# Will this change to a Trainium2 kernel pass its check?

The kernel runs 3 model parts in a row (gemma1b, dsv2, olmo1) on the 8 cores of one Trainium2 chip. It is written with Tile and Bass and kept as a source tree under src/, which a build step joins into one file. The check builds it, runs it in the instruction-level simulator with the race detector on, and compares the outputs with a reference. The source before the change passes.

## The change

~~~diff
--- a/src/olmo1/config.py
+++ b/src/olmo1/config.py
@@ -1,4 +1,4 @@
 BATCH, D, PAIRS = 48, 2048, 96
 SCALE = 0.088388348
-CHUNK = 16
+CHUNK, PLACES = 16, 4
 
--- a/src/olmo1/inputs.py
+++ b/src/olmo1/inputs.py
@@ -1,8 +1,8 @@
 from src.common.stream import tiles
-from src.olmo1.config import CHUNK
+from src.olmo1.config import CHUNK, PLACES
 def load_keys(k, chunk, after):
     h, b = divmod(CHUNK * chunk, 48)
-    k.m["keys", chunk] = k.stream.load(k.sb["o_keys"][:, chunk % 2], k.ins["olmo1_k_past"][b : b + CHUNK, h, :, :].rearrange("b s e -> s b e"), after)
+    k.m["keys", chunk] = k.stream.load(k.sb["o_keys"][:, chunk % PLACES], k.ins["olmo1_k_past"][b : b + CHUNK, h, :, :].rearrange("b s e -> s b e"), after)
 def load_projection(k, i, k0, k1, after):
     out, name = k.sb["o_w"][:, k0:k1, 256 * i : 256 * i + 256], "qkv"[i]
     k.m.setdefault(("o_w", i), []).append(k.stream.load(out, tiles(k.ins[f"olmo1_w_{name}"], k0, k1), after))
--- a/src/olmo1/keys.py
+++ b/src/olmo1/keys.py
@@ -1,10 +1,10 @@
 from src.common.ops import act_copy, copy, turn
-from src.olmo1.config import CHUNK
+from src.olmo1.config import CHUNK, PLACES
 def turn_half(k, chunk, part, bank, on_act):
     sb = k.sb
     k.pe.wait(k.m["keys", chunk], k.banks.free[bank])
     for i in range(8):
-        t = turn(k, k.banks.turn(bank, 128, 128, 128 * i), sb["o_keys"][:, chunk % 2, 8 * part + i, :], k.c["ident"], mark=i == 7)
+        t = turn(k, k.banks.turn(bank, 128, 128, 128 * i), sb["o_keys"][:, chunk % PLACES, 8 * part + i, :], k.c["ident"], mark=i == 7)
     k.m["keys read", chunk] = t
     pair = CHUNK * chunk + 8 * part
     out, src = sb["o_kT"][:, pair : pair + 8, :].rearrange("p a s -> p (a s)"), k.banks.turn(bank, 128, 1024)
--- a/src/olmo1/plan.py
+++ b/src/olmo1/plan.py
@@ -3,7 +3,7 @@
     row = k.sb.row
     row("B", 0, ("o_kT", [128, 96, 128], BF), ("o_w", [128, 16, 768], BF))
     row("B", 24576 + 8192, ("y2_all", [48, 8, 256], BF))
-    row("C", 0, ("o_keys", [128, 2, 16, 128], BF))
+    row("C", 0, ("o_keys", [128, 4, 16, 128], BF))
     at = row("C", 0, ("o_v0", [128, 64, 128], BF), ("y1T", [128, 8, 2, 48], BF), ("o_c", [128, 16, 48], BF), ("o_sq", [128, 16, 48], BF),
              ("o_mix", [128, 8, 2, 48], BF))
     assert at <= 22656
--- a/src/schedule.py
+++ b/src/schedule.py
@@ -91,9 +91,7 @@
     d_inputs.load_tiles(k, "w_lift", 0, 4)
     d_inputs.load_tiles(k, "w_o", 0, 16)
     d_inputs.pad(k, done)
-    for name, tiles in (("gate", (0, 4, 8, 12)), ("up", (0, 4))):
-        for k0 in tiles:
-            d_inputs.load_up(k, name, k0, k0 + 4, done)
+    d_inputs.load_up(k, "gate", 0, 4, done)
 UP = ((0, 2), (1, 3))
 def gemma1b_down(k, g, banks=(0, 1, 2)):
     for c in range(3):
@@ -113,13 +111,12 @@
     act_tables.use(k, "exp")
     gemma1b_down(k, 1, (7, 4, 5))
     fold.fold_lift(k)
-    late(0), late(1)
+    late(0), late(1), late(2)
     finish.start(k, 0, 7)
-    late(2)
+    late(3)
     finish.end(k, 0, 4)
-    late(3)
+    late(4)
     finish.send(k, 0, 5)
-    late(4)
     finish.start(k, 1, 6)
     late(5)
     finish.end(k, 1, 7)
@@ -144,8 +141,12 @@
 def turn_keys(k, banks, *halves):
     for n in halves:
         o_keys.turn_half(k, n // 2, n % 2, banks[n % 2], n % 2 == 1)
-        if n % 2 and n // 2 < 4:
-            o_inputs.load_keys(k, n // 2 + 2, k.m["keys read", n // 2])
+def stream_for_mlp(k):
+    for name, first in (("gate", 4), ("up", 0)):
+        for k0 in range(first, 16, 4):
+            d_inputs.load_up(k, name, k0, k0 + 4, k.m["yr", 0])
+    d_inputs.load_down(k, k.m["folded"])
+    k.m["kT free"] = k.m["up done", 2]
 def dsv2_attention(k):
     project.latents(k, 0, 4)
     project.rotate_keys(k, 0, 3)
@@ -156,15 +157,13 @@
     project.rotate_keys(k, 1, 3)
     queries(k, 1, (5, 6, 7))
     finish.rows(k, 1, (0, 1))
-    for k0 in (8, 12):
-        d_inputs.load_up(k, "up", k0, k0 + 4, k.m["kvT", 1])
-    d_inputs.load_down(k, k.m["folded"])
-    k.m["kT free"] = k.m["up done", 2]
     lift_half(k, 0, (4, 5, 2, 3))
     d_attend.scores(k, 0, 0, 6)
     d_attend.scores(k, 0, 1, 7)
     d_attend.softmax(k, 0, (6, 7))
     lift_half(k, 1, (4, 5, 0, 1))
+    for chunk, free in ((0, k.m["query", 1, 1]), (1, k.m["query", 1, 1]), (2, [k.m["kn", 1, 1], k.m["d_v", 1]])):
+        o_inputs.load_keys(k, chunk, free)
     d_attend.turn_probs(k, 0, 0, 2)
     d_attend.turn_probs(k, 0, 1, 3)
     d_attend.mix(k, 0, 0, 6)
@@ -172,6 +171,7 @@
     d_attend.scores(k, 1, 0, 4)
     d_attend.scores(k, 1, 1, 5)
     d_attend.softmax(k, 1, (4, 5))
+    turn_keys(k, (0, 1), 0)
     finish.start(k, 2, 0)
     finish.end(k, 2, 1)
     d_attend.turn_probs(k, 1, 0, 2)
@@ -179,27 +179,26 @@
     d_attend.mix(k, 1, 0, 6)
     d_attend.mix(k, 1, 1, 7)
     finish.rows(k, 2, (0, 1))
-    for c in (0, 1):
-        o_inputs.load_keys(k, c, [k.m["query", 1, 1], k.m["down", 2]])
-    warm(k, 6, 2)
+    turn_keys(k, (2, 3), 1, 2, 3)
     d_out.w_o(k, 0, 4)
     d_out.residual(k, 0, 4)
-    turn_keys(k, (6, 7), 0)
+    turn_keys(k, (6, 7), 4)
     d_out.send(k, 0, 0)
     d_out.w_o(k, 1, 5)
+    for chunk in (3, 4, 5):
+        o_inputs.load_keys(k, chunk, k.m["d_out", 1] if chunk == 3 else k.m["keys read", chunk - 4])
     d_out.residual(k, 1, 5)
-    turn_keys(k, (6, 7), 1)
+    turn_keys(k, (6, 7), 5)
     d_out.send(k, 1, 1)
-    turn_keys(k, (6, 7), 2, 3)
+    turn_keys(k, (6, 7), 6, 7)
     o_project.prepare(k)
     d_mlp.zero_rows(k)
 def stream_for_olmo1(k):
     for i in range(3):
         for k0 in (0, 8):
-            o_inputs.load_projection(k, i, k0, k0 + 8, k.m["xg", 0] if i + k0 == 0 else ())
-    free = [k.m["d_out", 1], k.m["xg", 1]]
+            o_inputs.load_projection(k, i, k0, k0 + 8, ())
     for part in (2, 3, 4):
-        o_inputs.load_values(k, part, free)
+        o_inputs.load_values(k, part, k.m["keys read", part] if part < 4 else k.m["y0_rows", 2].read)
 def dsv2_mlp_and_olmo1(k):
     up = lambda g, j: d_mlp.up_tile(k, g, j, UP[j % 2])
     def down(g, *quads, banks=(0, 1, 2, 3)):
@@ -212,14 +211,16 @@
     d_mlp.act(k, 0)
     up(1, 0)
     down(0, 0, 1, 2, 3, banks=(4, 5, 6, 7))
-    turn_keys(k, (4, 5), 4, 5)
+    turn_keys(k, (4, 5), 8, 9)
     up(1, 1)
-    turn_keys(k, (4, 5), 6, 7)
+    turn_keys(k, (4, 5), 10, 11)
     up(1, 2)
     d_mlp.finish(k, 0, 6)
     o_project.send(k)
     up(1, 3)
-    turn_keys(k, (4, 5), 8, 9)
+    for part in (0, 1):
+        o_inputs.load_values(k, part, k.m["keys read", part + 4])
+    o_inputs.load_wo(k, k.m["y1b", 0])
     up(1, 4)
     up(1, 5)
     d_mlp.act(k, 1)
@@ -232,14 +233,9 @@
         o_project.project(k, i, 5)
     o_project.token_scales(k, 4)
     down(1, 2, 3)
-    turn_keys(k, (6, 7), 10)
+    o_inputs.load_values(k, 5, k.m["d_y", 1].read)
     o_project.rotate(k, 4, 5)
-    turn_keys(k, (6, 7), 11)
     up(2, 1)
-    for part in (0, 1):
-        o_inputs.load_values(k, part, k.m["keys read", 5])
-    o_inputs.load_wo(k, k.m["y1b", 0])
-    o_inputs.load_values(k, 5, k.m["d_y", 1].read)
     o_attend.scores(k, 0, 96, 4)
     up(2, 2)
     o_attend.turn_scores(k, 4, 5, 6)
@@ -266,6 +262,7 @@
     gemma1b_out(k)
     stream_for_dsv2(k)
     gemma1b_mlp(k)
+    stream_for_mlp(k)
     dsv2_attention(k)
     stream_for_olmo1(k)
     dsv2_mlp_and_olmo1(k)
~~~

## Review

The diff widens o_keys from two to four places in row C and issues key loads before the dsv2 attention has ended. This look reads the hunk in src/olmo1/plan.py and its continuation: at what offsets do o_keys and the tiles after it lie in row C, and which tiles share the row?

~~~text
$ cat -n src/olmo1/plan.py | sed -n '1,60p'
1	from src.common.kit import BF, F32
2	def place(k):
3	    row = k.sb.row
4	    row("B", 0, ("o_kT", [128, 96, 128], BF), ("o_w", [128, 16, 768], BF))
5	    row("B", 24576 + 8192, ("y2_all", [48, 8, 256], BF))
6	    row("C", 0, ("o_keys", [128, 2, 16, 128], BF))
7	    at = row("C", 0, ("o_v0", [128, 64, 128], BF), ("y1T", [128, 8, 2, 48], BF), ("o_c", [128, 16, 48], BF), ("o_sq", [128, 16, 48], BF),
8	             ("o_mix", [128, 8, 2, 48], BF))
9	    assert at <= 22656
10	    row("D", 36864, ("o_v1", [128, 16, 128], BF))
11	    at = row("D", 46272, ("o_v2", [128, 16, 128], BF), ("o_wo", [128, 16, 256], BF))
12	    assert at == 58560
13	    at = row("D", 40960, ("o_e", [96, 128], F32), ("o_p", [96, 128], BF), ("o_pT", [128, 96], BF), ("o_qk", [128, 4, 48], BF),
14	             ("o_vT", [128, 96], F32), ("o_q", [128, 96], BF), ("o_qxk", [128, 96], F32))
15	    assert at <= 43712
16	    row("D", 25600, ("o_cg", [128, 16, 48], BF))
17	    row("D", 31232, ("o_s", [128, 96], F32))
~~~

The lines answer the placement: o_keys begins at C 0, and 4*16*128*2 = 16384 bytes make it as long as o_v0 at C 0; o_w follows o_kT in row B. From these row calls, which other tiles are placed in rows B, C and D across the tree?

~~~text
$ grep -rnE 'row\(|^ +\("[a-z]' src
src/olmo1/plan.py:4:    row("B", 0, ("o_kT", [128, 96, 128], BF), ("o_w", [128, 16, 768], BF))
src/olmo1/plan.py:5:    row("B", 24576 + 8192, ("y2_all", [48, 8, 256], BF))
src/olmo1/plan.py:6:    row("C", 0, ("o_keys", [128, 2, 16, 128], BF))
src/olmo1/plan.py:7:    at = row("C", 0, ("o_v0", [128, 64, 128], BF), ("y1T", [128, 8, 2, 48], BF), ("o_c", [128, 16, 48], BF), ("o_sq", [128, 16, 48], BF),
src/olmo1/plan.py:8:             ("o_mix", [128, 8, 2, 48], BF))
src/olmo1/plan.py:10:    row("D", 36864, ("o_v1", [128, 16, 128], BF))
src/olmo1/plan.py:11:    at = row("D", 46272, ("o_v2", [128, 16, 128], BF), ("o_wo", [128, 16, 256], BF))
src/olmo1/plan.py:13:    at = row("D", 40960, ("o_e", [96, 128], F32), ("o_p", [96, 128], BF), ("o_pT", [128, 96], BF), ("o_qk", [128, 4, 48], BF),
src/olmo1/plan.py:14:             ("o_vT", [128, 96], F32), ("o_q", [128, 96], BF), ("o_qxk", [128, 96], F32))
src/olmo1/plan.py:16:    row("D", 25600, ("o_cg", [128, 16, 48], BF))
src/olmo1/plan.py:17:    row("D", 31232, ("o_s", [128, 96], F32))
src/main.py:30:    nc.sync.dma_start(out=outs[1][0:128, :], in_=row("y1_all0"))
src/main.py:31:    nc.sync.dma_start(out=outs[2][:, :], in_=row("y2_all"))
src/main.py:32:    nc.sync.dma_start(out=outs[1][128:256, :], in_=row("y1_all1"))
src/gemma1b/plan.py:6:    row("A", 0, ("x_tok", [128, 3, 1152], BF), ("xT", [128, 9, 384], BF), ("w_k", [128, 9, 256], BF), ("w_v", [128, 9, 256], BF),
src/gemma1b/plan.py:7:        ("w_q", [128, 9, 256], BF), ("w_o", [128, 8, 1152], BF))
src/gemma1b/plan.py:8:    row("B", 0, ("w_gate", [128, KT * FF + PAD], BF), ("w_up", [128, KT * FF + PAD], BF), ("w_down", [128, 7, 1152], BF))
src/gemma1b/plan.py:9:    row("C", 22656, ("junk", [128, 3, 1152], BF), ("x48", [48, 1152], BF))
src/gemma1b/plan.py:10:    at = row("D", 0, ("mask", [128, 2, 384], BF), ("cos", [128, 3, 128], BF), ("sin", [128, 3, 128], BF), ("head_gains", [1, 512], BF),
src/gemma1b/plan.py:11:             ("ck", [128, 3, 256], F32), ("sk", [128, 3, 256], F32), ("cq", [128, 2, 256], F32), ("sq", [128, 2, 256], F32),
src/gemma1b/plan.py:12:             ("kT", [128, 2, 384], BF), ("qT", [128, 2, 192], BF), ("v", [128, 3, 256], BF), ("t1", [128, 2, 256], F32),
src/gemma1b/plan.py:13:             ("t2", [128, 2, 256], F32), ("kr", [128, 2, 256], BF), ("prob", [128, 2, 384], F32), ("probn", [128, 2, 384], BF),
src/gemma1b/plan.py:14:             ("probT", [128, 3, 192], BF))
src/gemma1b/plan.py:15:    at = row("D", at, ("mix_src", [128, 8, 2, 24], BF), ("mix", [128, 8, 2, 24], BF), ("cos_q", [128, 2, 128], BF), ("sin_q", [128, 2, 128], BF))
src/gemma1b/plan.py:17:    at = row("D", 32768, ("xo", [128, KT, OWN], BF), ("x1", [128, KT, OWN], F32))
src/gemma1b/plan.py:19:        at = row("D", at, (f"nsq{slot}", [128, KT, EACH], BF), (f"yg{slot}", [128, KT, EACH], F32), (f"x1g{slot}", [128, KT, EACH], F32))
src/gemma1b/plan.py:21:        at = row("D", at, (f"h_src{g}", [128, KT, EACH], BF), (f"yr_src{g}", [128, KT + 2, EACH], BF))
src/gemma1b/plan.py:22:    at = row("D", at, ("y0_tok", [16, 1152], BF))
src/gemma1b/plan.py:25:        row("D", BLOCK * g, (f"hT{g}", [128, 8, KT, EACH], BF), (f"hid{g}", [128, 7, 128], BF), (f"y_src{g}", [128, 8, KT, EACH], BF),
src/gemma1b/plan.py:27:    row("D", BLOCK * 2 + 2304 + 1792, ("gate2", [128, 7, 128], BF))
src/gemma1b/plan.py:28:    row("D", BLOCK * GROUPS, ("act1", [128, 2, 128], BF))
src/common/arena.py:27:    def row(self, zone, at, *items):
src/dsv2/plan.py:5:    row("C", 0, ("d_wq", [128, 9, 384], BF), ("d_wkv", [128, 9, 192], BF), ("d_lift", [128, 4, 512], BF), ("d_wo", [128, 16, 256], BF),
src/dsv2/plan.py:6:        ("d_down", [128, 6, 2048], BF))
src/dsv2/plan.py:7:    row("C", 27264, ("d_wq_raw", [128, 16, 384], BF), ("d_wkv_raw", [128, 16, 192], BF))
src/dsv2/plan.py:8:    row("A", 0, ("d_gate", [128, 16 * FF + PAD], BF), ("d_up", [128, 16 * FF + PAD], BF))
src/dsv2/plan.py:9:    at = row("D", 43712, *((f"yr{h}", [128, 8, 11, 16], BF) for h in (0, 1)),
src/dsv2/plan.py:12:    at = row("D", at, ("qn", [128, 2, 256], BF), ("q_raw", [128, 256], BF), ("q_rot", [128, 256], BF), ("d_t1", [128, 128], F32),
src/dsv2/plan.py:13:        ("d_t2", [128, 128], F32), ("d_cosT", [128, 256], BF), ("d_sinT", [128, 256], BF), ("d_mix_src", [128, 2, 128], BF),
src/dsv2/plan.py:14:        ("k_rot", [128, 256], BF), ("kn", [128, 2, 256], BF), ("fold", [128, 384], F32))
(53 lines in all)
~~~

The grep answers for the rows it printed, 40 of 53: in C, d_wq to d_wo end at 6912, 10368, 14464 and 22656, so places 2 and 3 now reach d_lift and d_wo; gate and up lie in A, and yr0 and yr1 in D. This look reads schedule.py, named by the diff: what is the exact order around stream_for_dsv2, gemma1b_mlp and its finish calls, and what are late and done?

~~~text
$ cat -n src/schedule.py | sed -n '64,143p'
64	    qkv.project(k, "v", 2)
65	    inputs.load_up(k, "w_up", 6, 9, k.pe.last)
66	    attend.scores(k, 0, 2)
67	    qkv.turn_rotated(k, "q", 1, 0)
68	    attend.scores(k, 1, 3)
69	    attend.softmax(k, (2, 3))
70	    qkv.values(k, 2)
71	    turn_x.own_x(k, 6)
72	    inputs.load_down(k, 0, 2, k.pe.last)
73	    attend.turn_probs(k, 0, 4)
74	    attend.turn_probs(k, 1, 5)
75	    attend.mix(k, 7)
76	def gemma1b_out(k):
77	    consts.turn_gains(k, 6)
78	    fold.turn_tables(k, 7)
79	    warm(k, 8, 5)
80	    d_inputs.load_kv(k, [k.m["mix"], k.m["kr", "q", 1], k.m["xo"]])
81	    d_inputs.load_tiles(k, "w_q", 0, 4)
82	    out.w_o(k, 0)
83	    for g in range(3):
84	        out.residual(k, g, (1, 6, 7)[g], 0)
85	    act_tables.use(k, "gelu")
86	def stream_for_dsv2(k):
87	    done = [k.m["x1", 2], k.m["y_attn"]]
88	    d_inputs.load_tiles(k, "w_q", 4, 10, k.m["hT", 0])
89	    inputs.load_down(k, 2, 7)
90	    d_inputs.load_tiles(k, "w_q", 10, 16)
91	    d_inputs.load_tiles(k, "w_lift", 0, 4)
92	    d_inputs.load_tiles(k, "w_o", 0, 16)
93	    d_inputs.pad(k, done)
94	    for name, tiles in (("gate", (0, 4, 8, 12)), ("up", (0, 4))):
95	        for k0 in tiles:
96	            d_inputs.load_up(k, name, k0, k0 + 4, done)
97	UP = ((0, 2), (1, 3))
98	def gemma1b_down(k, g, banks=(0, 1, 2)):
99	    for c in range(3):
100	        mlp.down_part(k, g, c, banks[c], c == 1)
101	def gemma1b_mlp(k):
102	    up = lambda g, j: mlp.up_tile(k, g, j, UP[j % 2])
103	    late = lambda j: mlp.late_tile(k, 2, j, UP[j % 2])
104	    for j in range(7):
105	        up(0, j)
106	        for i in {1: (0, 1), 2: (2, 3), 3: (4, 5), 4: (6, 7), 5: (8,)}.get(j, ()):
107	            fold.fold_tile(k, "wkv", i)
108	    for j in range(7):
109	        up(1, j)
110	        if j > 1:
111	            fold.fold_tile(k, "wq", 2 * j - 4), fold.fold_tile(k, "wq", min(2 * j - 3, 8))
112	    gemma1b_down(k, 0, (4, 5, 6))
113	    act_tables.use(k, "exp")
114	    gemma1b_down(k, 1, (7, 4, 5))
115	    fold.fold_lift(k)
116	    late(0), late(1)
117	    finish.start(k, 0, 7)
118	    late(2)
119	    finish.end(k, 0, 4)
120	    late(3)
121	    finish.send(k, 0, 5)
122	    late(4)
123	    finish.start(k, 1, 6)
124	    late(5)
125	    finish.end(k, 1, 7)
126	    late(6)
127	    finish.send(k, 1, 4)
128	    act_tables.use(k, "gelu")
129	    mlp.late_act(k, 2)
130	    act_tables.use(k, "exp")
131	def queries(k, g, banks):
132	    for part, bank in zip((2, 0, 1), banks):
133	        project.query_tile(k, g, part, bank)
134	    project.rotate_queries(k, g, banks[0])
135	def lift_half(k, g, banks):
136	    a, b, c, d = banks
137	    lift.latent_squares(k, g)
138	    lift.keys(k, g, 0, a)
139	    lift.keys(k, g, 1, b)
140	    lift.latent_scales(k, g, c)
141	    lift.values(k, g, d)
142	    lift.scale_keys(k, g, 0, a)
143	    lift.scale_keys(k, g, 1, b)
~~~

The row grep showed gemma1b tiles xo, x1, nsq, yg, x1g, h_src, yr_src in D from 32768, the last five in loops whose ranges were not printed. Following those rows and the reordered finish and late calls of the diff: how many slots has each tile, and at which offsets of D do they lie?

~~~text
$ cat -n src/gemma1b/plan.py | sed -n '1,40p'
1	from src.common.kit import BF, F32
2	from src.gemma1b.config import EACH, FF, GROUPS, KT, OWN, PAD
3	BLOCK = 8704
4	def place(k):
5	    row = k.sb.row
6	    row("A", 0, ("x_tok", [128, 3, 1152], BF), ("xT", [128, 9, 384], BF), ("w_k", [128, 9, 256], BF), ("w_v", [128, 9, 256], BF),
7	        ("w_q", [128, 9, 256], BF), ("w_o", [128, 8, 1152], BF))
8	    row("B", 0, ("w_gate", [128, KT * FF + PAD], BF), ("w_up", [128, KT * FF + PAD], BF), ("w_down", [128, 7, 1152], BF))
9	    row("C", 22656, ("junk", [128, 3, 1152], BF), ("x48", [48, 1152], BF))
10	    at = row("D", 0, ("mask", [128, 2, 384], BF), ("cos", [128, 3, 128], BF), ("sin", [128, 3, 128], BF), ("head_gains", [1, 512], BF),
11	             ("ck", [128, 3, 256], F32), ("sk", [128, 3, 256], F32), ("cq", [128, 2, 256], F32), ("sq", [128, 2, 256], F32),
12	             ("kT", [128, 2, 384], BF), ("qT", [128, 2, 192], BF), ("v", [128, 3, 256], BF), ("t1", [128, 2, 256], F32),
13	             ("t2", [128, 2, 256], F32), ("kr", [128, 2, 256], BF), ("prob", [128, 2, 384], F32), ("probn", [128, 2, 384], BF),
14	             ("probT", [128, 3, 192], BF))
15	    at = row("D", at, ("mix_src", [128, 8, 2, 24], BF), ("mix", [128, 8, 2, 24], BF), ("cos_q", [128, 2, 128], BF), ("sin_q", [128, 2, 128], BF))
16	    assert at <= 32768
17	    at = row("D", 32768, ("xo", [128, KT, OWN], BF), ("x1", [128, KT, OWN], F32))
18	    for slot in (0, 1):
19	        at = row("D", at, (f"nsq{slot}", [128, KT, EACH], BF), (f"yg{slot}", [128, KT, EACH], F32), (f"x1g{slot}", [128, KT, EACH], F32))
20	    for g in range(GROUPS):
21	        at = row("D", at, (f"h_src{g}", [128, KT, EACH], BF), (f"yr_src{g}", [128, KT + 2, EACH], BF))
22	    at = row("D", at, ("y0_tok", [16, 1152], BF))
23	    assert at <= 43712
24	    for g in range(GROUPS):
25	        row("D", BLOCK * g, (f"hT{g}", [128, 8, KT, EACH], BF), (f"hid{g}", [128, 7, 128], BF), (f"y_src{g}", [128, 8, KT, EACH], BF),
26	            (f"y_dst{g}", [128, 8, KT, EACH], BF))
27	    row("D", BLOCK * 2 + 2304 + 1792, ("gate2", [128, 7, 128], BF))
28	    row("D", BLOCK * GROUPS, ("act1", [128, 2, 128], BF))
~~~

In the new order late(2) precedes finish.start(k, 0, 7), and in gemma1b/plan.py xo, x1, two slots, the h_src and yr_src pairs and y0_tok follow one another from D 32768, with o_v1 at D 36864. Following the finish calls and y0_rows of the diff: which engine reads y0_tok and yr_src last, and what does y0_rows 2 read guarantee to the part-4 load?

~~~text
$ cat -n src/gemma1b/finish.py | sed -n '1,70p'
1	from src.common.kit import ALU, F32, I32
2	from src.common.norms import squares, token_scale
3	from src.common.ops import act_copy, tt, turn
4	from src.gemma1b.config import EACH, KT
5	from src.gemma1b.mlp import total
6	from src.gemma1b.out import norm_end, norm_start, own
7	def start(k, g, bank):
8	    y, ready = total(k, g, bank)
9	    k.banks.free[bank] = norm_start(k, g, y, ready, k.g["g_m2"])
10	def y0_of(k, g):
11	    return k.sb[f"yr_src{g}"][:, 0:9, :]
12	def end(k, g, bank):
13	    sb, y = k.sb, y0_of(k, g)
14	    a = norm_end(k, g, bank)
15	    k.dve.wait(a)
16	    k.m["y0b", g] = k.m["norm free", g % 2] = tt(k.dve, y, sb[f"yg{g % 2}"][:], sb["x1"][:, :, own(g)], ALU.add)
17	    if g < 2:
18	        k.m["y0 sq", g] = squares(k, y, k.m["y0b", g], sb[f"nsq{g % 2}"][:])
19	def send(k, g, bank):
20	    sb, src = k.sb, k.sb[f"yr_src{g}"]
21	    ones = [sb["twos"][:] if kt < 7 else sb["ones"][:] for kt in range(KT)]
22	    ready = [k.m["y0 sq", g], k.m["twos"]]
23	    scale = src.bitcast(F32)[:].rearrange("p a b -> p (a b)")[:, 72:88]
24	    a = k.m["norm free", g % 2] = token_scale(k, sb[f"nsq{g % 2}"][:], ready, scale, 2048, bank, ones)
25	    k.m["yr", g] = k.exchange.gather(sb[f"yr{g}"].bitcast(I32)[:].rearrange("p r a b -> p r (a b)"), src.bitcast(I32)[:].rearrange("p a b -> p (a b)"),
26	                                      "R p f -> S p R f", after=[a, k.m["y0b", g]])
27	def rows(k, g, banks):
28	    sb, done, before = k.sb, [], k.m.get("y0 read")
29	    k.pe.wait(k.m["y0b", g])
30	    for b, k0, k1 in ((banks[0], 0, 5), (banks[1], 5, 9)):
31	        k.pe.wait(k.banks.free[b])
32	        for kt in range(k0, k1):
33	            t = turn(k, k.banks.turn(b, EACH, 128, 128 * (kt - k0)), y0_of(k, g)[:, kt, :], k.c["ident"], mark=kt == k1 - 1)
34	        k.act.wait(t, before)
35	        e = k.banks.free[b] = act_copy(k, sb["y0_tok"][:, 128 * k0 : 128 * k1], k.banks.turn(b, EACH, 128 * (k1 - k0)))
36	        done.append(e)
37	    k.m["y0_rows", g] = k.exchange.gather(k.out_rows[g][:, :, :], sb["y0_tok"][:], "R p f -> S R p f", after=done)
38	    k.m["y0 read"] = k.m["y0_rows", g].read
~~~

The diff passes waits to load_keys, load_values and load_wo, and an empty one to load_projection. This look reads src/olmo1/inputs.py, where those live: to which queue does each go, which bytes does each part of the values fill, and which waits are added to the ones passed?

~~~text
$ cat -n src/olmo1/inputs.py | sed -n '1,40p'
1	from src.common.stream import tiles
2	from src.olmo1.config import CHUNK
3	def load_keys(k, chunk, after):
4	    h, b = divmod(CHUNK * chunk, 48)
5	    k.m["keys", chunk] = k.stream.load(k.sb["o_keys"][:, chunk % 2], k.ins["olmo1_k_past"][b : b + CHUNK, h, :, :].rearrange("b s e -> s b e"), after)
6	def load_projection(k, i, k0, k1, after):
7	    out, name = k.sb["o_w"][:, k0:k1, 256 * i : 256 * i + 256], "qkv"[i]
8	    k.m.setdefault(("o_w", i), []).append(k.stream.load(out, tiles(k.ins[f"olmo1_w_{name}"], k0, k1), after))
9	def load_values(k, part, after):
10	    h, b = divmod(CHUNK * part, 48)
11	    out = k.sb["o_v0"][:, CHUNK * part : CHUNK * part + CHUNK, :] if part < 4 else k.sb[f"o_v{part - 3}"][:]
12	    k.m.setdefault("o_v", []).append(k.stream.load(out, k.ins["olmo1_v_past"][b : b + CHUNK, h, :, :].rearrange("b s e -> s b e"), after))
13	def load_wo(k, after):
14	    k.m["o_wo"] = k.stream.load(k.sb["o_wo"][:], tiles(k.ins["olmo1_w_o"], 0, 16), after)
~~~

finish.py lines 27-38 show ACT writing y0_tok and one gather reading it; inputs.py answers that its loads go through stream.load with the waits passed; what else read guarantees is open. The import names src/common/stream. This look reads that file: does each load wait on one queue in order, and how is read counted?

~~~text
$ grep -rnE . src/common/stream.py
1:from src.common.lanes import Mark
2:def tiles(dram, k0, k1, p=128):
3:    return dram[p * k0 : p * k1, :].rearrange("(k p) c -> p k c", p=p)
4:class Stream:
5:    def __init__(self, k, depth=16):
6:        self.k, self.depth, self.count = k, depth, 0
7:        self.ring = [k.tc.alloc_semaphore(f"stream{i}") for i in range(depth)]
8:    def load(self, out, in_, after=()):
9:        sp = self.k.sp
10:        sp.wait(after)
11:        turn, slot = divmod(self.count, self.depth)
12:        self.count += 1
13:        if turn:
14:            sp.wait(Mark(self.ring[slot], 16 * turn))
15:        sp.eng.dma_start(out=out, in_=in_).then_inc(self.ring[slot], 16)
16:        return Mark(self.ring[slot], 16 * (turn + 1))
~~~

finish.py lines 25, 33 and 37 read yr_src and y0_tok, which o_v1 overlaps, and the row grep printed some of the dsv2 tiles in D; other readers and tiles stay open. Following the key names in the diff's waits, this grep asks: where are d_out, xg, query, kn, d_v, up done, kT free, folded and y1b set, and which lines use them or yr_src?

~~~text
$ grep -rnE 'yr_src|y0_of|"(d_out|xg|query|kn|d_v|up done|kT free|folded|y1b|down|d_y|y_attn|yr)", ?|"(kT free|folded)"|def gather|y0_tok' src
src/olmo1/project.py:13:    k.m["y1T"] = k.exchange.gather(k.sb["y1T"][:], k.sb["y1b"][:, :, 0:48], "R p m t -> S p R m t", after=[k.m["y1b", 0]])
src/olmo1/keys.py:12:    lane.wait(t, k.m["kT free"])
src/gemma1b/mlp.py:26:    k.m["up done", g] = t
src/gemma1b/mlp.py:54:        k.m["down", g] = t
src/gemma1b/plan.py:21:        at = row("D", at, (f"h_src{g}", [128, KT, EACH], BF), (f"yr_src{g}", [128, KT + 2, EACH], BF))
src/gemma1b/plan.py:22:    at = row("D", at, ("y0_tok", [16, 1152], BF))
src/gemma1b/finish.py:10:def y0_of(k, g):
src/gemma1b/finish.py:11:    return k.sb[f"yr_src{g}"][:, 0:9, :]
src/gemma1b/finish.py:13:    sb, y = k.sb, y0_of(k, g)
src/gemma1b/finish.py:20:    sb, src = k.sb, k.sb[f"yr_src{g}"]
src/gemma1b/finish.py:25:    k.m["yr", g] = k.exchange.gather(sb[f"yr{g}"].bitcast(I32)[:].rearrange("p r a b -> p r (a b)"), src.bitcast(I32)[:].rearrange("p a b -> p (a b)"),
src/gemma1b/finish.py:33:            t = turn(k, k.banks.turn(b, EACH, 128, 128 * (kt - k0)), y0_of(k, g)[:, kt, :], k.c["ident"], mark=kt == k1 - 1)
src/gemma1b/finish.py:35:        e = k.banks.free[b] = act_copy(k, sb["y0_tok"][:, 128 * k0 : 128 * k1], k.banks.turn(b, EACH, 128 * (k1 - k0)))
src/gemma1b/finish.py:37:    k.m["y0_rows", g] = k.exchange.gather(k.out_rows[g][:, :, :], sb["y0_tok"][:], "R p f -> S R p f", after=done)
src/schedule.py:161:    d_inputs.load_down(k, k.m["folded"])
src/schedule.py:162:    k.m["kT free"] = k.m["up done", 2]
src/schedule.py:183:        o_inputs.load_keys(k, c, [k.m["query", 1, 1], k.m["down", 2]])
src/schedule.py:199:            o_inputs.load_projection(k, i, k0, k0 + 8, k.m["xg", 0] if i + k0 == 0 else ())
src/schedule.py:200:    free = [k.m["d_out", 1], k.m["xg", 1]]
src/schedule.py:241:    o_inputs.load_wo(k, k.m["y1b", 0])
src/schedule.py:242:    o_inputs.load_values(k, 5, k.m["d_y", 1].read)
src/common/exchange.py:25:    def gather(self, out, in_, word, after=()):
src/dsv2/mlp.py:6:    k.pe.wait(k.m["d_pad"], k.m[w], k.m["xg", h], k.banks.free[bank])
src/dsv2/mlp.py:47:        k.m["d_y", g] = k.exchange.scatter(sb[f"d_y_dst{g}"][:], src[:], "R p S i t -> S p R i t", after=parts)
src/dsv2/mlp.py:51:    k.pe.wait(k.m["d_y", g], k.banks.free[bank])
src/dsv2/mlp.py:56:    k.m["y1b", g] = k.banks.free[bank] = tt(k.dve, sb["y1b"][:, :, cols], y, sb["x2"][:, :, cols], ALU.add)
src/dsv2/project.py:11:    k.pe.wait(k.m["yr", g], k.m["d_wkv"], k.banks.free[bank])
src/dsv2/project.py:16:    k.dve.wait(t, k.m["yr", g])
src/dsv2/project.py:26:    k.pe.wait(k.m["yr", g], k.m["d_wq"], k.banks.free[bank])
src/dsv2/project.py:30:    k.dve.wait(t, k.m["yr", g])
src/dsv2/project.py:34:    k.m["query", g, part] = k.banks.free[bank] = e
src/dsv2/project.py:49:    k.m["q_rot", g] = _rotate(k, k.sb["q_rot"][:, _cols(g)], k.sb["q_raw"][:, _cols(g)], k.m["query", g, 2], bank, g, k.c["swap64"])
src/dsv2/rows.py:4:    k.pe.wait([k.m["y1b", g] for g in ((0, 1), (2,))[tile]], k.banks.free[bank])
src/dsv2/plan.py:14:        ("k_rot", [128, 256], BF), ("kn", [128, 2, 256], BF), ("fold", [128, 384], F32))
src/dsv2/plan.py:18:        ("d_probT0", [128, 2, 128], BF), ("d_v", [128, 2, 256], BF), ("d_mix0", [128, 8, 2, 128], BF))
src/dsv2/plan.py:25:    row("D", 3584, ("y1_tok", [128, 2, 256], BF), *((f"d_hid{g}", [128, 6, n], BF) for g, (_, n) in enumerate(GROUPS)), ("y1b", [128, 2, 256], BF))
src/dsv2/fold.py:13:    dve.wait(k.m.get(f"d_{what}_raw"), k.m.get(("loaded", f"d_{what}_raw")), k.m["gains"], k.m.get("folded"))
src/dsv2/fold.py:22:    k.m["folded"] = k.m[f"d_{what}"] = a
src/dsv2/fold.py:42:    k.m["folded"] = t
src/dsv2/lift.py:30:    k.m["kn", g, h] = k.banks.free[bank] = tt(k.dve, out, k.banks.acc(bank, 128, 128), k.sb[f"lat_r{g}"][:], ALU.mult)
(47 lines in all)
~~~

stream.py answers the queue question: loads wait in turn on SP alone, each behind those before it. The grep hid seven of 47 lines, so d_out and d_v setters stay open; how read is counted stays open too. The row grep pointed to src/dsv2/plan.py: which dsv2 tiles lie over D 36864 to 40960, and does anything but d_wkv, d_lift and d_wo share C under o_keys?

~~~text
$ cat -n src/dsv2/plan.py | sed -n '1,40p'
1	from src.common.kit import BF, F32
2	from src.dsv2.config import FF, GROUPS, PAD
3	def place(k):
4	    row = k.sb.row
5	    row("C", 0, ("d_wq", [128, 9, 384], BF), ("d_wkv", [128, 9, 192], BF), ("d_lift", [128, 4, 512], BF), ("d_wo", [128, 16, 256], BF),
6	        ("d_down", [128, 6, 2048], BF))
7	    row("C", 27264, ("d_wq_raw", [128, 16, 384], BF), ("d_wkv_raw", [128, 16, 192], BF))
8	    row("A", 0, ("d_gate", [128, 16 * FF + PAD], BF), ("d_up", [128, 16 * FF + PAD], BF))
9	    at = row("D", 43712, *((f"yr{h}", [128, 8, 11, 16], BF) for h in (0, 1)),
10	             *((f"kvT{h}", [128, 512], BF) for h in (0, 1)), *((f"kv_src{h}", [128, 64], BF) for h in (0, 1)),
11	             *((f"k_raw{h}", [128, 128], BF) for h in (0, 1)))
12	    at = row("D", at, ("qn", [128, 2, 256], BF), ("q_raw", [128, 256], BF), ("q_rot", [128, 256], BF), ("d_t1", [128, 128], F32),
13	        ("d_t2", [128, 128], F32), ("d_cosT", [128, 256], BF), ("d_sinT", [128, 256], BF), ("d_mix_src", [128, 2, 128], BF),
14	        ("k_rot", [128, 256], BF), ("kn", [128, 2, 256], BF), ("fold", [128, 384], F32))
15	    assert k.sb.at["fold"] == 58304 and at <= 60096
16	    row("D", 60096, ("x2", [128, 2, 256], F32))
17	    row("D", 0, ("lat_sq0", [128, 4, 128], BF), ("lat_r0", [128, 128], F32), ("d_prob0", [128, 2, 128], F32), ("d_probn0", [128, 2, 128], BF),
18	        ("d_probT0", [128, 2, 128], BF), ("d_v", [128, 2, 256], BF), ("d_mix0", [128, 8, 2, 128], BF))
19	    row("D", 8704, ("lat_sq1", [128, 4, 128], BF), ("lat_r1", [128, 128], F32), ("d_probn1", [128, 2, 256], BF), ("d_probT1", [128, 2, 256], BF))
20	    row("D", 13312, ("d_mix1", [128, 8, 2, 128], BF))
21	    row("D", 17408, ("xg1", [128, 8, 258], BF), ("d_prob1", [128, 2, 256], F32))
22	    row("D", 27136, ("xg0", [128, 8, 258], BF), ("xg_src", [128, 2, 258], BF))
23	    row("D", 12288, ("x2_sq", [128, 2, 256], BF))
24	    row("D", 0, ("r2", [128, 256], F32), ("d_a", [128, 6, 128], BF))
25	    row("D", 3584, ("y1_tok", [128, 2, 256], BF), *((f"d_hid{g}", [128, 6, n], BF) for g, (_, n) in enumerate(GROUPS)), ("y1b", [128, 2, 256], BF))
26	    row("D", 8704, *((f"d_y_src{g}", [128, 8, 2, n], BF) for g, (_, n) in enumerate(GROUPS)))
27	    for g, place_ in enumerate((58560, 43712, 32768)):
28	        row("D", place_, (f"d_y_dst{g}", [128, 8, 2, GROUPS[g][1]], BF))
29	    row("B", 24576, ("y1_all0", [128, 8, 256], BF), ("y1_all1", [128, 8, 256], BF))
~~~

finish.py lines 25 and 37 showed both yr and y0_rows leaving through k.exchange.gather, and the grep pointed to src/common/exchange.py line 25. The diff replaces the wait of part 4 by y0_rows 2 read. Which semaphore and count does read name, on which queue do gathers run, and does an earlier gather's source read precede it?

~~~text
$ cat -n src/common/exchange.py | sed -n '1,70p'
1	from concourse import mybir
2	from src.common.lanes import Mark
3	F32 = mybir.dt.float32
4	class Exchange:
5	    def __init__(self, k):
6	        self.k, self.sends = k, 0
7	        self.all_read = []
8	    def _send(self, after, out, in_, **word):
9	        pool = self.k.pool
10	        pool.wait(after)
11	        n, self.sends = self.sends, self.sends + 1
12	        arrived, read = self.k.tc.alloc_semaphore(f"arrived{n}"), self.k.tc.alloc_semaphore(f"read{n}")
13	        trigger = pool.eng.remote_dma_broadcast_einops(out, in_, remote_sem=arrived, local_sem=read, **word)
14	        mark = Mark(arrived, trigger.ins.remote_sem_inc())
15	        mark.read = Mark(read, pool.eng.remote_dma_broadcast_local_sem_inc)
16	        mark.ready = after
17	        self.all_read.append(mark.read)
18	        return mark
19	    def prime(self):
20	        sb = self.k.sb
21	        if "prime_src" not in sb.tensors:
22	            self.k.m["prime_src"] = self.k.pool.done(self.k.nc.gpsimd.memset(sb.tiny("prime_src", [128, 2], F32)[:], 0.0))
23	        landing = sb.tiny(f"prime{self.sends}", [128, 8, 2], F32)
24	        self.all_read.append(self.gather(landing[:], sb["prime_src"][:], "R p c -> S p R c", after=[self.k.m["prime_src"]]))
25	    def gather(self, out, in_, word, after=()):
26	        return self._send(after, out, in_, repeat=word)
27	    def scatter(self, out, in_, word, after=()):
28	        return self._send(after, out, in_, rearrange=word)
~~~

dsv2/plan.py answers: C under o_keys holds d_wq, d_wkv, d_lift and d_wo; d_y_dst2 begins at D 32768. In exchange.py each send has its own read semaphore on Pool; no line there orders an earlier source read. Where are d_out, d_v and up done set, who reads d_wo and d_lift, and who still uses junk and x48 under the earlier d_down load?

~~~text
$ grep -rnE 'junk|x48"|"d_out"|"d_v"|"d_lift"|"d_wo"|"d_wkv"\]|"d_wq"\]|"up done"|def (late|up_tile|down|w_o|residual|values|keys|latents|query)|GROUPS *=|GROUPS, |kvT|d_mix"' src
src/olmo1/out.py:3:def w_o(k, bank):
src/gemma1b/config.py:9:GROUPS, EACH = 3, 16
src/gemma1b/inputs.py:5:from src.gemma1b.config import FF, GROUPS, HIDDEN, KT, PAD, WINDOW
src/gemma1b/inputs.py:20:    x, x48 = k.ins["gemma1b_x"], k.sb["x48"]
src/gemma1b/inputs.py:21:    k.m["x48"] = [k.stream.load(x48[16 * g : 16 * g + 16, :], x[bass.ds(k.sp_pid * 16 + 128 * g, 16), :]) for g in range(GROUPS)]
src/gemma1b/mlp.py:4:def up_tile(k, g, j, banks):
src/gemma1b/mlp.py:17:def late_tile(k, g, j, banks):
src/gemma1b/mlp.py:26:    k.m["up done", g] = t
src/gemma1b/mlp.py:27:def late_act(k, g):
src/gemma1b/mlp.py:39:def down_part(k, g, c, bank, on_act):
src/gemma1b/turn_x.py:22:    x, out, junk = sb["x_tok"][:, i, :], sb["x_ssq"][:, i : i + 1], sb["junk"][:, i, :]
src/gemma1b/turn_x.py:26:        inst = k.nc.vector.tensor_tensor_reduce(out=junk, in0=x, in1=x, scale=1.0, scalar=0.0, op0=ALU.mult, op1=ALU.add, accum_out=out)
src/gemma1b/turn_x.py:29:        a = activate(k, junk, x, ACT.Square, accum=out)
src/gemma1b/turn_x.py:41:    k.pe.wait(k.m["x48"], k.m["consts"], k.banks.free[bank])
src/gemma1b/turn_x.py:43:        t = turn(k, k.banks.turn(bank, 128, OWN, OWN * kt), k.sb["x48"][:, 128 * kt : 128 * kt + 128], k.c["ident"][0:48, 0:48], mark=kt == KT - 1)
src/gemma1b/plan.py:2:from src.gemma1b.config import EACH, FF, GROUPS, KT, OWN, PAD
src/gemma1b/plan.py:9:    row("C", 22656, ("junk", [128, 3, 1152], BF), ("x48", [48, 1152], BF))
src/gemma1b/plan.py:28:    row("D", BLOCK * GROUPS, ("act1", [128, 2, 128], BF))
src/gemma1b/qkv.py:13:def keys(k, kt):
src/gemma1b/qkv.py:21:def values(k, i):
src/gemma1b/qkv.py:35:    k.act.wait(k.m["proj", what, i], k.m.get("junk"))
src/gemma1b/qkv.py:36:    a = k.m["junk"] = activate(k, sb["junk"][0:n, 0, 0:256], src, ACT.Square, accum=ssq)
src/gemma1b/out.py:5:def w_o(k, bank):
src/gemma1b/out.py:30:def residual(k, g, bank, y_bank):
src/schedule.py:160:        d_inputs.load_up(k, "up", k0, k0 + 4, k.m["kvT", 1])
src/schedule.py:162:    k.m["kT free"] = k.m["up done", 2]
src/schedule.py:200:    free = [k.m["d_out", 1], k.m["xg", 1]]
src/schedule.py:205:    def down(g, *quads, banks=(0, 1, 2, 3)):
src/dsv2/config.py:7:GROUPS = ((0, 48), (48, 80), (128, 128))
src/dsv2/inputs.py:16:    out = {"w_q": "d_wq_raw", "w_lift": "d_lift", "w_o": "d_wo"}[name]
src/dsv2/mlp.py:3:from src.dsv2.config import FF, GROUPS, HIDDEN, LAST, half
src/dsv2/mlp.py:15:def up_tile(k, g, j, banks):
src/dsv2/mlp.py:31:def down(k, g, i, quad, bank, on_act):
src/dsv2/project.py:9:def latents(k, g, bank):
src/dsv2/project.py:11:    k.pe.wait(k.m["yr", g], k.m["d_wkv"], k.banks.free[bank])
src/dsv2/project.py:13:        mm(k, out[:, 0:64], sb["d_wkv"][:, kt, 0:128], y[:, bass.ds(k.pe_parity * 4, 4), kt, :], kt == 0, kt == YT - 1)
src/dsv2/project.py:15:        t = mm(k, out[:, 64:192], sb["d_wkv"][:, kt, 64:192], y[:, :, kt, :], kt == 0, kt == YT - 1, mark=kt == YT - 1)
src/dsv2/project.py:19:    k.m["kvT", g] = k.exchange.gather(sb[f"kvT{g}"][:].rearrange("p (r t) -> p r t", r=8), sb[f"kv_src{g}"][:], "R p t -> S p R t", after=[e])
src/dsv2/project.py:24:def query_tile(k, g, part, bank):
src/dsv2/project.py:26:    k.pe.wait(k.m["yr", g], k.m["d_wq"], k.banks.free[bank])
(67 lines in all)
~~~

Whether an earlier source read precedes y0_rows 2 read is still unshown by exchange.py, so the consumers' chain may carry it. The earlier grep showed folded set at lines 22 and 42 of src/dsv2/fold.py, and the moved load_down waits on it. Does that mark stand after every read of the raw tiles that d_down overlays from C 27264?

~~~text
$ cat -n src/dsv2/fold.py | sed -n '1,48p'
1	from src.common.kit import ALU, BF, F32
2	from src.common.ops import copy, stt, ts, turn
3	def _pairs(out, src, temp):
4	    if out.shape[1] == 192:
5	        return [(out, src, temp)]
6	    by_head = lambda a: a.rearrange("p (h c) -> p h c", h=2)
7	    return [(by_head(out[:, 0:256]), by_head(src)[:, :, 0:128], by_head(temp)[:, :, 0:128]),
8	            (by_head(out[:, 256:384]), by_head(src)[:, :, 128:192], by_head(temp)[:, :, 128:192])]
9	def fold_tile(k, what, j):
10	    sb, dve, g = k.sb, k.dve, k.g["d_a"]
11	    dest, raw, n = sb[f"d_{what}"], sb[f"d_{what}_raw"], {"wkv": 192, "wq": 384}[what]
12	    temp = sb["fold"][:, 0:n]
13	    dve.wait(k.m.get(f"d_{what}_raw"), k.m.get(("loaded", f"d_{what}_raw")), k.m["gains"], k.m.get("folded"))
14	    if j < 7:
15	        a = ts(dve, temp, raw[:, j + 9, :], g[:, j + 9 : j + 10], ALU.mult)
16	        dve.wait(a)
17	    for out, src, t in _pairs(dest[:, j, :], raw[:, j, :], temp):
18	        if j < 7:
19	            a = stt(dve, out, src, g[:, j : j + 1], t, ALU.mult, ALU.add)
20	        else:
21	            a = ts(dve, out, src, g[:, j : j + 1], ALU.mult)
22	    k.m["folded"] = k.m[f"d_{what}"] = a
23	def fold_lift(k):
24	    k.dve.wait(k.m["loaded", "d_lift"], k.m["gains"])
25	    for j in range(4):
26	        k.m["d_lift"] = ts(k.dve, k.sb["d_lift"][:, j, :], k.sb["d_lift"][:, j, :], k.g["d_c"][:, j : j + 1], ALU.mult)
27	def turn_tables(k, bank):
28	    wide = k.sb["fold"][:].bitcast(BF)[:, 0:512].rearrange("p (a b c d) -> p a b c d", a=2, b=2, c=4)
29	    k.pool.wait(k.m["dsv2_small"])
30	    for at, name in enumerate(("cos", "sin")):
31	        for i in (0, 1):
32	            a = copy(k.pool, wide[:, at, i], k.sb[f"d_{name}"][:, i, :].unsqueeze(1).to_broadcast([128, 4, 32]))
33	    k.pe.wait(a, k.banks.free[bank])
34	    for at in (0, 1):
35	        for i in (0, 1):
36	            src = wide[:, at, i].rearrange("p a b -> p (a b)")
37	            t = turn(k, k.banks.turn(bank, 128, 128, 256 * at + 128 * i), src, k.c["ident"], mark=i == 1)
38	    k.act.wait(t)
39	    from_psum = lambda name, at: k.act.done(k.nc.scalar.copy(k.sb[name][:], k.banks.turn(bank, 128, 256, at)))
40	    from_psum("d_cosT", 0)
41	    k.m["d_tables"] = k.banks.free[bank] = from_psum("d_sinT", 256)
42	    k.m["folded"] = t
~~~

fold.py answers yes: turn_tables sets folded in gemma1b_out, then fold_tile resets it on DVE, after the raw reads. The setter of up done is mlp.py line 26, under late_tile; turn_x.py uses junk and x48, and qkv.py uses junk. The capped lines showed no setter of d_out or d_v and no reader of d_wo or d_lift: those stay open. Does the check confirm a pass?

## Verdict

1. The change gives o_keys four places, turns keys sooner, reorders late tiles and replaces load waits. 2. Before, two places ended at C 8192, and part 4 waited for d_out 1 and xg 1. Now place 2 covers C 8192-12288, over d_wkv and d_lift, and place 3 C 12288-16384, over d_lift and d_wo; chunk 2 waits for kn and d_v, chunk 3 for d_out 1. Their setters in full were not read: open, likely sound. 3. Values parts 0-3 fill the same four places; they wait for keys read 4, 5, 2, 3, the last chunk in each place. Closed by inputs.py:9-12 and the diff. 4. The weightiest risk is part 4: o_v1, D 36864-40960, overlaps slot 1, h_src, yr_src and the start of y0_tok. The y0_rows 2 read follows the ACT copies (finish.py:34-38), each behind the former read. The older yr sends rest on SP order (stream.py:9-15): part 4 stands behind chunk 3 and its d_out 1, likely reached only after peers used yr 1. 5. o_kT waits for up done 2 (keys.py:12, mlp.py:26); d_down waits for folded, after the DVE raw reads (fold.py:13-22). o_w lost xg 0 but follows chunk 3 on SP. 6. Gathers run on Pool (exchange.py:7-13), so they do not queue behind SP waits, though their marks may depend on SP loads; the printed waits name earlier work, so a cycle is unlikely. It likely passes.

Forecast: passes.

## The check

~~~text
tile_stack_gemma1b_dsv2_olmo1.py: 42 modules, 1575 lines
Relative error of output 0 in the simulator: 4.993e-03
Relative error of output 1 in the simulator: 6.618e-03
Relative error of output 2 in the simulator: 7.546e-03
1 passed
~~~

## What the pass rests on

The check confirmed a pass, with relative errors of 4.993e-03 to 7.546e-03, which does not show why. The part-4 load waits for y0_rows 2 read and otherwise stands behind the SP loads ahead of it. This look follows the stream_for_olmo1 hunk: in the changed schedule, what is called between finish.rows(k, 2, ...) and that load?

~~~text
$ cat -n src/schedule.py | sed -n '141,204p'
141	def turn_keys(k, banks, *halves):
142	    for n in halves:
143	        o_keys.turn_half(k, n // 2, n % 2, banks[n % 2], n % 2 == 1)
144	def stream_for_mlp(k):
145	    for name, first in (("gate", 4), ("up", 0)):
146	        for k0 in range(first, 16, 4):
147	            d_inputs.load_up(k, name, k0, k0 + 4, k.m["yr", 0])
148	    d_inputs.load_down(k, k.m["folded"])
149	    k.m["kT free"] = k.m["up done", 2]
150	def dsv2_attention(k):
151	    project.latents(k, 0, 4)
152	    project.rotate_keys(k, 0, 3)
153	    queries(k, 0, (5, 6, 7))
154	    gemma1b_down(k, 2)
155	    finish.rows(k, 0, (3, 4))
156	    project.latents(k, 1, 4)
157	    project.rotate_keys(k, 1, 3)
158	    queries(k, 1, (5, 6, 7))
159	    finish.rows(k, 1, (0, 1))
160	    lift_half(k, 0, (4, 5, 2, 3))
161	    d_attend.scores(k, 0, 0, 6)
162	    d_attend.scores(k, 0, 1, 7)
163	    d_attend.softmax(k, 0, (6, 7))
164	    lift_half(k, 1, (4, 5, 0, 1))
165	    for chunk, free in ((0, k.m["query", 1, 1]), (1, k.m["query", 1, 1]), (2, [k.m["kn", 1, 1], k.m["d_v", 1]])):
166	        o_inputs.load_keys(k, chunk, free)
167	    d_attend.turn_probs(k, 0, 0, 2)
168	    d_attend.turn_probs(k, 0, 1, 3)
169	    d_attend.mix(k, 0, 0, 6)
170	    d_attend.mix(k, 0, 1, 7)
171	    d_attend.scores(k, 1, 0, 4)
172	    d_attend.scores(k, 1, 1, 5)
173	    d_attend.softmax(k, 1, (4, 5))
174	    turn_keys(k, (0, 1), 0)
175	    finish.start(k, 2, 0)
176	    finish.end(k, 2, 1)
177	    d_attend.turn_probs(k, 1, 0, 2)
178	    d_attend.turn_probs(k, 1, 1, 3)
179	    d_attend.mix(k, 1, 0, 6)
180	    d_attend.mix(k, 1, 1, 7)
181	    finish.rows(k, 2, (0, 1))
182	    turn_keys(k, (2, 3), 1, 2, 3)
183	    d_out.w_o(k, 0, 4)
184	    d_out.residual(k, 0, 4)
185	    turn_keys(k, (6, 7), 4)
186	    d_out.send(k, 0, 0)
187	    d_out.w_o(k, 1, 5)
188	    for chunk in (3, 4, 5):
189	        o_inputs.load_keys(k, chunk, k.m["d_out", 1] if chunk == 3 else k.m["keys read", chunk - 4])
190	    d_out.residual(k, 1, 5)
191	    turn_keys(k, (6, 7), 5)
192	    d_out.send(k, 1, 1)
193	    turn_keys(k, (6, 7), 6, 7)
194	    o_project.prepare(k)
195	    d_mlp.zero_rows(k)
196	def stream_for_olmo1(k):
197	    for i in range(3):
198	        for k0 in (0, 8):
199	            o_inputs.load_projection(k, i, k0, k0 + 8, ())
200	    for part in (2, 3, 4):
201	        o_inputs.load_values(k, part, k.m["keys read", part] if part < 4 else k.m["y0_rows", 2].read)
202	def dsv2_mlp_and_olmo1(k):
203	    up = lambda g, j: d_mlp.up_tile(k, g, j, UP[j % 2])
204	    def down(g, *quads, banks=(0, 1, 2, 3)):
~~~

The wait of part 4 was read in the diff; the setters of d_out and the mix gather were never printed. Following d_out.w_o, d_out.send and d_attend.mix in the diff: which lines of src/dsv2 set d_out, and which exchange does each of the d_mix and xg tiles pass through?

~~~text
$ grep -rnE 'd_out|d_mix|xg|exchange\.|"d_v"|\.read' src/dsv2
src/dsv2/mlp.py:6:    k.pe.wait(k.m["d_pad"], k.m[w], k.m["xg", h], k.banks.free[bank])
src/dsv2/mlp.py:8:        t = mm(k, k.banks.acc(bank, 128, n), k.sb[w][:, FF * kt + h0 : FF * kt + h0 + 128], k.sb[f"xg{h}"][:, kt // 2, 128 * (kt % 2) + c0 : 128 * (kt % 2) + c0 + n],
src/dsv2/mlp.py:47:        k.m["d_y", g] = k.exchange.scatter(sb[f"d_y_dst{g}"][:], src[:], "R p S i t -> S p R i t", after=parts)
src/dsv2/project.py:19:    k.m["kvT", g] = k.exchange.gather(sb[f"kvT{g}"][:].rearrange("p (r t) -> p r t", r=8), sb[f"kv_src{g}"][:], "R p t -> S p R t", after=[e])
src/dsv2/rows.py:9:    k.m["y1_rows", tile] = k.exchange.gather(sb[f"y1_all{tile}"][:], sb["y1_tok"][:, tile, :], "R p c -> S p R c", after=[e])
src/dsv2/plan.py:13:        ("d_t2", [128, 128], F32), ("d_cosT", [128, 256], BF), ("d_sinT", [128, 256], BF), ("d_mix_src", [128, 2, 128], BF),
src/dsv2/plan.py:18:        ("d_probT0", [128, 2, 128], BF), ("d_v", [128, 2, 256], BF), ("d_mix0", [128, 8, 2, 128], BF))
src/dsv2/plan.py:20:    row("D", 13312, ("d_mix1", [128, 8, 2, 128], BF))
src/dsv2/plan.py:21:    row("D", 17408, ("xg1", [128, 8, 258], BF), ("d_prob1", [128, 2, 256], F32))
src/dsv2/plan.py:22:    row("D", 27136, ("xg0", [128, 8, 258], BF), ("xg_src", [128, 2, 258], BF))
src/dsv2/lift.py:37:    k.m["d_v", g] = k.banks.free[bank] = activate(k, k.sb["d_v"][:, g, :], k.banks.acc(bank, 128, 256), ACT.Copy, scale=k.sb[f"lat_rows{g}"][:])
src/dsv2/attend.py:13:    k.act.wait(k.m["y", 2].read if g else None)
src/dsv2/attend.py:26:    k.pe.wait(k.m["d_probT", g, h], [k.m["d_v", i] for i in range(g + 1)], k.banks.free[bank])
src/dsv2/attend.py:28:        t = mm(k, out, sb["d_v"][:, b, 128 * h : 128 * h + 128], sb[f"d_probT{g}"][:, h, 128 * b : 128 * b + 128], b == 0, b == g, mark=b == g)
src/dsv2/attend.py:29:    k.act.wait(t, k.m["d_mix", 0].read if g else None)
src/dsv2/attend.py:30:    e = k.banks.free[bank] = act_copy(k, sb["d_mix_src"][:, h, :], out)
src/dsv2/attend.py:32:        k.m["d_mix", g] = k.exchange.gather(sb[f"d_mix{g}"][:], sb["d_mix_src"][:], "R p h t -> S p R h t", after=[e, k.m["y0b", 2] if g else None])
src/dsv2/out.py:10:    k.pe.wait(k.m["d_mix", g], k.m["loaded", "d_wo"], k.banks.free[bank])
src/dsv2/out.py:13:            k.m["d_out", g] = mm(k, k.banks.acc(bank, 128, 128, 128 * m), sb["d_wo"][:, j, 128 * m : 128 * m + 128],
src/dsv2/out.py:14:                                 sb[f"d_mix{g}"][:, j // 2, j % 2, :], j == 0, j == 15, mark=j == 15)
src/dsv2/out.py:18:    dve.wait(k.m["d_out", g], k.m["gains"])
src/dsv2/out.py:24:    e = tt(dve, sb["xg_src"][:, g, 0:256].rearrange("p (m t) -> p m t", m=2), sb["x2"][:, :, _cols(g)], over_tokens(k.g["d_m"], 128), ALU.mult)
src/dsv2/out.py:25:    k.m["xg_src", g] = e
src/dsv2/out.py:33:    a = k.banks.free[bank] = copy(k.dve, sb["xg_src"].bitcast(F32)[:, g, 128:129], k.banks.acc(bank, 128, 1))
src/dsv2/out.py:34:    before = [k.m["y0b", 2], k.m["y0_rows", 2].read] if g else []
src/dsv2/out.py:35:    k.m["xg", g] = k.exchange.gather(sb[f"xg{g}"].bitcast(I32)[:], sb["xg_src"].bitcast(I32)[:, g, :], "R p c -> S p R c", after=[a, k.m["xg_src", g], *before])
src/dsv2/out.py:39:    k.dve.wait(k.m["xg", g])
src/dsv2/out.py:40:    parts = sb[f"xg{g}"].bitcast(F32)[:, :, 128:129].rearrange("p r c -> p c r")
~~~

The lines answer both: turn_keys, w_o, load_keys, residual, the sends, prepare, zero_rows, the projection loads and value parts 2 and 3 lie between; out.py:10-14 sets d_out on PE and lines 34-35 hold the xg 1 send behind y0_rows 2 read. The loads of that stretch ahead of part 4 are passed no xg. Does the simulator's library treat the source read of a remote broadcast as an access that its race detector orders by the local semaphore?

~~~text
$ grep -rnE 'RaceCondition|local_sem' lib/concourse
(library or docs, not printed)
~~~

This look reads the race detector's stub: when does an open source read conflict with a later write by another queue?

~~~text
$ cat -n lib/concourse/race_detector.pyi | sed -n '85,160p'
(library or docs, not printed)
~~~

SP in the lines read from schedule.py 188-201 waits on PE marks and y0_rows 2 read. With that last wait gone, does the part-4 load still count as ordered after the y0_rows 2 source read?

In src/schedule.py line 201 the part-4 load waits for y0_rows 2 read. That load fills o_v1, D 36864 to 40960, and y0_tok begins at D 40160, so the last send of y0_tok reads bytes that the load writes. Formerly xg 1 carried this order, because src/dsv2/out.py lines 34-35 hold its send behind the same read. The SP waits ahead in lines 188-201, d_out 1 and keys read 0, 1, 2 and 3, are PE marks that likely know nothing of that read. Without the wait, the race detector should report a write of o_v1 against the send's read.

~~~diff
--- a/src/schedule.py
+++ b/src/schedule.py
@@ -198,7 +198,7 @@
         for k0 in (0, 8):
             o_inputs.load_projection(k, i, k0, k0 + 8, ())
     for part in (2, 3, 4):
-        o_inputs.load_values(k, part, k.m["keys read", part] if part < 4 else k.m["y0_rows", 2].read)
+        o_inputs.load_values(k, part, k.m["keys read", part] if part < 4 else ())
 def dsv2_mlp_and_olmo1(k):
     up = lambda g, j: d_mlp.up_tile(k, g, j, UP[j % 2])
     def down(g, *quads, banks=(0, 1, 2, 3)):
~~~

The build likely succeeds and the run should stop with a RaceCondition: the SP load into o_v1 is not ordered after the remote send on Pool that reads y0_tok, around D 40160 to 40960.

~~~text
tile_stack_gemma1b_dsv2_olmo1.py: 42 modules, 1575 lines
E   concourse.bass_interp.WorkerRaceCondition: Worker process crashed during simulation: 1 (exit code 1), 2 (exit code 1), 3 (exit code 1), 4 (exit code 1), 5 (exit code 1), 6 (exit code 1), 7 (exit code 1)
E   Worker 1 raised bass_rust.RaceCondition: Single-core race (core 0)
E   WRITE(timed_kernel/o_v1_225) without proper synchronization with prior op READ(timed_kernel/y0_tok_140) that updates read16 to 16, but this WRITE only waited on read16 >= 0. The prior op reads the source of core 0's remote-DMA group 16: 7 of 8 directions arrived; core 0 semaphore 160: arrival value 4, this WRITE is ordered after 0; core 3 semaphore 160: arrival value 16, this WRITE is ordered after 0; core 5 semaphore 160: arrival value 16, this WRITE is ordered after 0; core 1 semaphore 160: arrival value 16, this WRITE is ordered after 0; core 4 semaphore 160: arrival value 12, this WRITE is ordered after 0; core 6 semaphore 160: arrival value 12, this WRITE is ordered after 0; core 2 semaphore 160: arrival value 16, this WRITE is ordered after 0 (semaphore values counted in increments since the start of the program). The current op is SDMA packets on HWDGE queue of SP (qSPDynamicHW) engines 0,1,2,3,4,5,6,7,8,9,10,11,12,13,14,15 (#56 on engine 0).
E   Prior Instruction I-2375 :  PL RemoteDMABroadcastHostgenTriggerAnt wait:S[lane_act]>=111 out=[dt.bfloat16@y0_rows2_set:[[1, 1], [1, 147456]]] in=[dt.bfloat16@timed_kernel/y0_tok_140_set:[[1152, 16], [1, 1152]]] contiguous_bytes=2304 remote_sem=160 remote_sem_name=arrived16 local_sem_update=SyncUpdate(sync_type='semaphore', id=161, ant_name='read16', update_mode='sem-add-imm', update_value=16, update_reg=None) src_stride_d=0 src_stride_i=262144 src_stride_j=0 dst_stride_s=36864 dst_stride_i=2304 dst_stride_j=0 dim_i=16 dim_j=1 dst_shared=True cce=0 cce_dtype=0 replica_group_size=8 port_peer_only=False  layer=timed_kernel
E   Current Instruction I-2586 :  SP DMACopy wait:S[stream8]>=48 out=[dt.bfloat16@timed_kernel/o_v1_225_set:[[2048, 128], [128, 16], [1, 128]]] in=[dt.bfloat16@olmo1_v_past_set+540672:[[128, 128], [32768, 16], [1, 128]]] queue=qSPDynamicHW mode=Copy oob_is_err=True cce_op=AluOpType.bypass single_packet=False ant_dge_precooked=True  update:S[stream8]+=16 layer=timed_kernel
E   Prior READ AP: PhysicalAccessPattern(ap=[[1152, 16], [1, 1152]], offset=0, dtype=dt.bfloat16, dynamic_ap_info=None, memref='timed_kernel/y0_tok_140', memsetref='timed_kernel/y0_tok_140_set', shape_register=None, bass_ap=None)
E   Current WRITE AP: PhysicalAccessPattern(ap=[[2048, 128], [128, 16], [1, 128]], offset=0, dtype=dt.bfloat16, dynamic_ap_info=None, memref='timed_kernel/o_v1_225', memsetref='timed_kernel/o_v1_225_set', shape_register=None, bass_ap=None)
E   Shadow view of prior READ:1134
E   Shadow view of current WRITE:1519
E   Prior Instruction Traceback:
E     File "test_sim_stack_gemma1b_dsv2_olmo1.py", line 1161, in test_tile_stack_gemma1b_dsv2_olmo1
E       _rtest()
E     File "test_sim_stack_gemma1b_dsv2_olmo1.py", line 867, in test_tile_stack_gemma1b_dsv2_olmo1
E       _ret = tile_stack_gemma1b_dsv2_olmo1_kernel(tc, ins, outs)
E     File "src/main.py:25, in tile_stack_gemma1b_dsv2_olmo1_kernel
E       schedule__run(k)
E     File "src/schedule.py:266, in schedule__run
E       schedule__dsv2_attention(k)
E     File "src/schedule.py:181, in schedule__dsv2_attention
E       gemma1b_finish__rows(k, 2, (0, 1))
E     File "src/gemma1b/finish.py:37, in gemma1b_finish__rows
E       k.m["y0_rows", g] = k.exchange.gather(k.out_rows[g][:, :, :], sb["y0_tok"][:], "R p f -> S R p f", after=done)
E     File "src/common/exchange.py:26, in gather
E       return self._send(after, out, in_, repeat=word)
E     File "src/common/exchange.py:13, in _send
E       trigger = pool.eng.remote_dma_broadcast_einops(out, in_, remote_sem=arrived, local_sem=read, **word)
E     File "concourse/bass.py", line 830, in remote_dma_broadcast_einops
E   Current Instruction Traceback:
E     File "test_sim_stack_gemma1b_dsv2_olmo1.py", line 1161, in test_tile_stack_gemma1b_dsv2_olmo1
E       _rtest()
E     File "test_sim_stack_gemma1b_dsv2_olmo1.py", line 867, in test_tile_stack_gemma1b_dsv2_olmo1
E       _ret = tile_stack_gemma1b_dsv2_olmo1_kernel(tc, ins, outs)
E     File "src/main.py:25, in tile_stack_gemma1b_dsv2_olmo1_kernel
E       schedule__run(k)
E     File "src/schedule.py:267, in schedule__run
E       schedule__stream_for_olmo1(k)
E     File "src/schedule.py:201, in schedule__stream_for_olmo1
E       olmo1_inputs__load_values(k, part, k.m["keys read", part] if part < 4 else ())
E     File "src/olmo1/inputs.py:12, in olmo1_inputs__load_values
...
E     File "src/common/stream.py:15, in load
E       sp.eng.dma_start(out=out, in_=in_).then_inc(self.ring[slot], 16)
E   caused by RuntimeError: in instruction I-2586: OpDebugInfo(OpDebugInfoData { op_name: None, tensorizer_id: None, filename: Some("tile_stack_gemma1b_dsv2_olmo1.py"), lineno: Some(144), bass_funcname: Some("common_stream__Stream.load"), kernel_name: Some("test_tile_stack_gemma1b_dsv2_olmo1:timed_kernel"), 
E   (The other workers' errors are in this exception's `raised`, and on stderr.)
1 failed
~~~

## Why

In the changed kernel, the part-4 load on SP writes o_v1, placed from D 36864, and src/schedule.py line 201 holds it until y0_rows 2 read. That mark names read16 of the message, the semaphore of the Pool send of y0_tok (src/gemma1b/finish.py line 37), whose tile shares o_v1's last bytes. The kernel passed with that wait; with an empty wait in its place, the race detector raised RaceCondition: the write was ordered only after read16 >= 0, while the send's read brings it to 16. The runs do not isolate the other changed waits or the four places of o_keys.

The load of o_v1 held when ordered after the last y0_tok send's read, through xg 1 before the change and directly after it, and raced when neither wait stood.

Read before the verdict: src/olmo1/plan.py:1-60, src/schedule.py:64-143, src/gemma1b/plan.py:1-40, src/gemma1b/finish.py:1-70, src/olmo1/inputs.py:1-40, src/dsv2/plan.py:1-40, src/common/exchange.py:1-70, src/dsv2/fold.py:1-48.
